# Will this change to a Trainium2 kernel pass its check?

The kernel runs 3 model parts in a row (pythia1b, helium, granmoe) on the 8 cores of one Trainium2 chip. It is written with Tile and Bass and kept as a source tree under src/, which a build step joins into one file. The check builds it, runs it in the instruction-level simulator with the race detector on, and compares the outputs with a reference. The source before the change passes.

## The change

~~~diff
--- a/src/common/store.py
+++ b/src/common/store.py
@@ -10,5 +10,5 @@
     k.sp.dma_start(out=k.outs[1].rearrange("(n p) d -> p n d", p=96), in_=k.a["rows_h"])
 def decoded(k):
     for i in range(4):
-        k.sp.dma_start(out=k.outs[2][:, 256 * i : 256 * i + 256], in_=k.a["g_out"][PADDED * i : PADDED * i + SEQS, :])
+        (k.sp, k.act)[i % 2].dma_start(out=k.outs[2][:, 256 * i : 256 * i + 256], in_=k.a["g_out"][PADDED * i : PADDED * i + SEQS, :])
 
--- a/src/granmoe/attend.py
+++ b/src/granmoe/attend.py
@@ -8,9 +8,11 @@
     k.bank(bank)
     k.hold(k.pe, k.q_ready)
     out = k.a.f32(bank, P, LANES, 48)
-    for pair in range(PAIRS):
-        q = k.a["g_q"][:, pair, :, :].rearrange("p a g -> p (a g)")
-        for lane in range(LANES):
+    for lane in range(LANES):
+        if lane == LANES - 1:
+            k.hold(k.pe, k.key_ready)
+        for pair in range(PAIRS):
+            q = k.a["g_q"][:, pair, :, :].rearrange("p a g -> p (a g)")
             keys = k.a["keys_t"][:, pair, ROWS * lane : ROWS * lane + P]
             last = k.pe.matmul(out[:, lane, 4 * pair : 4 * pair + 4], keys, q, start=True, stop=True)
     return k.done("pe", last)
--- a/src/granmoe/body.py
+++ b/src/granmoe/body.py
@@ -1,10 +1,9 @@
-from src.common.exchange import arrival, sent
+from src.common.exchange import sent
 from src.common.fold import rows_from_tiles
 from src.granmoe import attend, finish, project
 from src.helium import finish as h_finish
 def decode(k):
     k.act.preload_act_table_set("natural_log_exp_and_others")
-    k.hold(k.pe, arrival(k, "x"))
     squared = project.inputs(k, 0)
     project.root(k, 1, squared)
     project.keep(k, 2, project.products(k, 2))
--- a/src/granmoe/project.py
+++ b/src/granmoe/project.py
@@ -1,3 +1,4 @@
+from src.common.exchange import arrival
 from src.common.kit import ALU
 from src.common.norms import inverse_root
 from src.common.shapes import CORES, P
@@ -12,6 +13,7 @@
     out = k.a.f32(bank, P, TILES * SEQS)
     tiles = k.a["recv_y"].rearrange("p i (j t) -> p i j t", j=2)[:, 0:4, :, 168:192]
     k.pe.matmul(out.rearrange("p (i j t) -> p i j t", i=4, j=2), k.a["ident"], tiles, start=True, stop=False)
+    k.hold(k.pe, arrival(k, "x"))
     for r in range(CORES):
         last = k.pe.matmul(out, k.a["ident"], k.a["recv_x"][:, r, :], start=False, stop=r == CORES - 1)
     x = k.a["g_x"][:, :, :SEQS]
@@ -43,10 +45,10 @@
 def keep(k, bank, projected):
     out, mask = k.a.f32(bank, P, 4, SEQS), k.a["g_mask"]
     k.hold(k.dve, projected)
-    k.dve.tensor_tensor(k.a["g_q"], by_group(out[:, 0:2, :]), mask, ALU.mult)
+    k.q_ready = k.done("dve", k.dve.tensor_tensor(k.a["g_q"], by_group(out[:, 0:2, :]), mask, ALU.mult))
     k.hold(k.dve, k.keys_repeated)
     key = out[:, 2, :].rearrange("p (r a) -> p r a", a=2)
     k.settle("dve", k.dve.tensor_tensor(k.a["g_ktmp"], key, mask[:, :, :, 0], ALU.mult))
-    k.q_ready = k.done("dve", k.dve.tensor_tensor(k.a["keys_t"][:, :, PAST], k.a["g_ktmp"][:, :, 0], k.a["g_ktmp"][:, :, 1], ALU.add))
+    k.key_ready = k.done("dve", k.dve.tensor_tensor(k.a["keys_t"][:, :, PAST], k.a["g_ktmp"][:, :, 0], k.a["g_ktmp"][:, :, 1], ALU.add))
     k.release(bank, k.done("dve", k.dve.tensor_tensor(k.a["g_v"], out[:, 3, :], k.a["g_root"], ALU.mult)))
 
--- a/src/pythia1b/prompt.py
+++ b/src/pythia1b/prompt.py
@@ -9,15 +9,16 @@
     k.h_a_ready, k.h_m_ready, k.turned = [None] * 16, [None] * 16, []
     vectors.widen_biases(k)
     k.act.preload_act_table_set("natural_log_exp_and_others")
-    warm(k, 24)
+    warm(k, 40)
     norm.emit(k)
     vectors.spread_gains(k)
-    warm(k, 12)
+    warm(k, 18)
 def projections(k):
     filled = {}
     for n in spread.ROW_ORDER:
         for pair in range(2):
             filled[pair] = spread.transpose(k, n, pair)
+        warm(k, 4)
     for pair in range(8):
         spread.evacuate(k, pair, filled[pair])
         for d in (2 * pair, 2 * pair + 1):
~~~

## Review

The change moves the wait on arrival x, splits q_ready into q_ready and key_ready, reorders the score matmuls by lane, moves two stores to the act queue and adds warm matmuls. What does src/granmoe/project.py do before and after the moved wait, and where are g_q, keys_t and g_ktmp written?

~~~text
$ cat -n src/granmoe/project.py | sed -n '1,51p'
1	from src.common.kit import ALU
2	from src.common.norms import inverse_root
3	from src.common.shapes import CORES, P
4	from src.granmoe.config import PAIRS, PAST, SEQS, TILES, WIDTH
5	def by_group(ap):
6	    return ap.rearrange("p g (r a) -> p r a g", a=2)
7	def clear(k):
8	    k.pool.memset(k.a["g_x"], 0.0)
9	    k.cleared = k.settle("pool", k.pool.memset(k.a["g_mix"], 0.0))
10	def inputs(k, bank):
11	    k.bank(bank)
12	    out = k.a.f32(bank, P, TILES * SEQS)
13	    tiles = k.a["recv_y"].rearrange("p i (j t) -> p i j t", j=2)[:, 0:4, :, 168:192]
14	    k.pe.matmul(out.rearrange("p (i j t) -> p i j t", i=4, j=2), k.a["ident"], tiles, start=True, stop=False)
15	    for r in range(CORES):
16	        last = k.pe.matmul(out, k.a["ident"], k.a["recv_x"][:, r, :], start=False, stop=r == CORES - 1)
17	    x = k.a["g_x"][:, :, :SEQS]
18	    k.hold(k.dve, k.done("pe", last), k.cleared)
19	    k.x_ready = k.done("dve", k.dve.tensor_copy(x, out.rearrange("p (d t) -> p d t", t=SEQS)))
20	    k.release(bank, k.x_ready)
21	    k.hold(k.dve, k.x_ready)
22	    return k.done("dve", k.dve.tensor_tensor(k.a["g_sq"], x, x, ALU.mult))
23	def root(k, bank, squared):
24	    k.bank(bank)
25	    k.hold(k.pe, squared)
26	    out = k.a.f32(bank, P, SEQS)
27	    for d in range(TILES):
28	        last = k.pe.matmul(out, k.a["ones"], k.a["g_sq"][:, d, :], start=d == 0, stop=d == TILES - 1)
29	    k.hold(k.act, k.done("pe", last))
30	    rooted = inverse_root(k, k.a["g_root"], out, WIDTH, k.a["eps"])
31	    k.release(bank, rooted)
32	    k.hold(k.dve, rooted)
33	    root = k.a["g_root"].rearrange("p (r a) -> p r a", a=2).unsqueeze(3).broadcast_to([P, PAIRS, 2, 2])
34	    k.settle("dve", k.dve.tensor_tensor(k.a["g_mask"], k.a["parity"], root, ALU.mult))
35	def products(k, bank):
36	    k.bank(bank)
37	    k.hold(k.pe, k.x_ready)
38	    out = k.a.f32(bank, P, 4, SEQS)
39	    for slot, w in enumerate((k.a["f_q"][:, :, 0, :], k.a["f_q"][:, :, 1, :], k.a["f_k"], k.a["f_v"])):
40	        for d in range(TILES):
41	            last = k.pe.matmul(out[:, slot, :], w[:, d, :], k.a["g_x"][:, d, :SEQS], start=d == 0, stop=d == TILES - 1)
42	    return k.done("pe", last)
43	def keep(k, bank, projected):
44	    out, mask = k.a.f32(bank, P, 4, SEQS), k.a["g_mask"]
45	    k.hold(k.dve, projected)
46	    k.dve.tensor_tensor(k.a["g_q"], by_group(out[:, 0:2, :]), mask, ALU.mult)
47	    k.hold(k.dve, k.keys_repeated)
48	    key = out[:, 2, :].rearrange("p (r a) -> p r a", a=2)
49	    k.settle("dve", k.dve.tensor_tensor(k.a["g_ktmp"], key, mask[:, :, :, 0], ALU.mult))
50	    k.q_ready = k.done("dve", k.dve.tensor_tensor(k.a["keys_t"][:, :, PAST], k.a["g_ktmp"][:, :, 0], k.a["g_ktmp"][:, :, 1], ALU.add))
51	    k.release(bank, k.done("dve", k.dve.tensor_tensor(k.a["g_v"], out[:, 3, :], k.a["g_root"], ALU.mult)))
~~~

The change reorders the score matmuls in src/granmoe/attend.py. Which tiles do the score matmuls and the later steps read?

~~~text
$ cat -n src/granmoe/attend.py | sed -n '1,75p'
1	from concourse import bass_isa, mybir
2	from src.common.kit import ACT, ALU
3	from src.common.shapes import P
4	from src.granmoe.config import LANES, NEW, PADDED, PAIRS, ROWS, SCORE_SCALE, SEQS
5	def rows_of(lane):
6	    return ROWS if lane < LANES - 1 else NEW + 1
7	def scores(k, bank):
8	    k.bank(bank)
9	    k.hold(k.pe, k.q_ready)
10	    out = k.a.f32(bank, P, LANES, 48)
11	    for pair in range(PAIRS):
12	        q = k.a["g_q"][:, pair, :, :].rearrange("p a g -> p (a g)")
13	        for lane in range(LANES):
14	            keys = k.a["keys_t"][:, pair, ROWS * lane : ROWS * lane + P]
15	            last = k.pe.matmul(out[:, lane, 4 * pair : 4 * pair + 4], keys, q, start=True, stop=True)
16	    return k.done("pe", last)
17	def softmax(k, bank, scored):
18	    out, top, diff = k.a.f32(bank, P, LANES, 48), k.a["g_top"], k.a["g_diff"]
19	    k.hold(k.dve, scored)
20	    over_lanes = k.dve.tensor_reduce(top[:, 0, :], out.rearrange("p l n -> p n l"), axis=mybir.AxisListType.X, op=ALU.max)
21	    k.hold(k.pool, k.done("dve", over_lanes))
22	    k.hold(k.dve, k.done("pool", k.pool.partition_all_reduce(top[:, 1, :], top[:, 0, :], P, bass_isa.ReduceOp.max)))
23	    every = top[:, 1, :].unsqueeze(1).broadcast_to([P, LANES, 48])
24	    subtracted = k.done("dve", k.dve.tensor_tensor(diff, out, every, ALU.subtract))
25	    k.release(bank, subtracted)
26	    k.hold(k.act, subtracted)
27	    return k.done("act", k.act.activation(k.a["g_p"], diff, ACT.Exp, scale=SCORE_SCALE))
28	def sums(k, banks, powers):
29	    for bank in banks:
30	        k.bank(bank)
31	    k.hold(k.pe, powers)
32	    p, total, new = k.a["g_p"], k.a.f32(banks[0], P, 48), k.a.f32(banks[1], P, 48)
33	    for lane in range(LANES):
34	        rows = rows_of(lane)
35	        last = k.pe.matmul(total, k.a["ones"][:rows, :], p[:rows, lane, :], start=lane == 0, stop=lane == LANES - 1)
36	    summed = k.done("pe", last)
37	    weighed = k.done("pe", k.pe.matmul(new, k.a["pick_new"], p[: NEW + 1, LANES - 1, :], start=True, stop=True))
38	    tmp = k.a["g_tmp"]
39	    k.hold(k.dve, summed)
40	    k.settle("dve", k.dve.reciprocal(tmp[:, 0, :], total))
41	    k.dve.tensor_tensor(tmp[:, 0, :], tmp[:, 0, :], k.a["parity"].rearrange("p r a g -> p (r a g)"), ALU.mult)
42	    k.hold(k.dve, weighed)
43	    v = k.a["g_v"].unsqueeze(2).broadcast_to([P, SEQS, 2])
44	    both = k.dve.tensor_tensor(tmp[:, 1, :].rearrange("p (t g) -> p t g", g=2), new.rearrange("p (t g) -> p t g", g=2), v, ALU.mult)
45	    ready = k.done("dve", both)
46	    for bank in banks:
47	        k.release(bank, ready)
48	def mix(k, bank):
49	    k.bank(bank)
50	    k.hold(k.pe, k.values_made)
51	    out, p = k.a.f32(bank, P, 48), k.a["g_p"]
52	    for pair in range(PAIRS):
53	        for lane in range(LANES):
54	            rows = rows_of(lane)
55	            v, weights = k.a["v_past"][:rows, lane, P * pair : P * (pair + 1)], p[:rows, lane, 4 * pair : 4 * pair + 4]
56	            last = k.pe.matmul(out[:, 4 * pair : 4 * pair + 4], v, weights, start=lane == 0, stop=lane == LANES - 1)
57	    tmp = k.a["g_tmp"]
58	    k.hold(k.dve, k.done("pe", last), k.now("dve"))
59	    added = k.settle("dve", k.dve.tensor_tensor(tmp[:, 2, :], tmp[:, 1, :], out, ALU.add))
60	    k.release(bank, added)
61	    mixed = k.a["g_mix"][:, :PAIRS].rearrange("p r a g -> p (r a g)")
62	    return k.done("dve", k.dve.tensor_tensor(mixed, tmp[:, 2, :], tmp[:, 0, :], ALU.mult))
63	def output(k, bank, mixed):
64	    k.bank(bank)
65	    k.hold(k.pe, mixed, *k.stream.marks("g_wo"))
66	    out = k.a.f32(bank, P, 256)
67	    for i in range(4):
68	        for g in range(2):
69	            weights = k.a["g_mix"][:, :, :, g].rearrange("p r a -> p (r a)")
70	            rows, w = out[PADDED * i : PADDED * (i + 1), :], k.a["g_wo"][:, g, 256 * i : 256 * i + 256]
71	            last = k.pe.matmul(rows, weights, w, start=g == 0, stop=g == 1)
72	    k.hold(k.act, k.done("pe", last))
73	    kept = k.done("act", k.act.copy(k.a["g_part"], out))
74	    k.release(bank, kept)
75	    return kept
~~~

The line project.py 14 showed the first matmul reading recv_y ahead of the moved wait. Where over src/ are recv_y, recv_x, g_q, keys_t, g_ktmp, g_mask and q_ready named?

~~~text
$ grep -rnE 'recv_y|recv_x|g_q|keys_t|g_ktmp|g_mask|q_ready|keys_repeated|values_made' src
src/schedule.py:51:    exchange.gather(k, "y", exchange.flat(k.a["own_b"]), k.a["recv_y"], *k.folded_b)
src/schedule.py:66:    exchange.gather(k, "x", k.a["send_x"], k.a["recv_x"], *k.shared.values(), arrival(k, "rows_a"))
src/pythia1b/plan.py:30:    ("recv_y", "act", 39936, (P, 8, 2 * HALF), BF16, "down_b", "decode"),
src/pythia1b/second.py:14:    k.keys_transposed = [prepare.transpose_keys(k, group, bank) for group, bank in enumerate(KEY_BANKS)]
src/granmoe/project.py:13:    tiles = k.a["recv_y"].rearrange("p i (j t) -> p i j t", j=2)[:, 0:4, :, 168:192]
src/granmoe/project.py:16:        last = k.pe.matmul(out, k.a["ident"], k.a["recv_x"][:, r, :], start=False, stop=r == CORES - 1)
src/granmoe/project.py:34:    k.settle("dve", k.dve.tensor_tensor(k.a["g_mask"], k.a["parity"], root, ALU.mult))
src/granmoe/project.py:44:    out, mask = k.a.f32(bank, P, 4, SEQS), k.a["g_mask"]
src/granmoe/project.py:46:    k.dve.tensor_tensor(k.a["g_q"], by_group(out[:, 0:2, :]), mask, ALU.mult)
src/granmoe/project.py:47:    k.hold(k.dve, k.keys_repeated)
src/granmoe/project.py:49:    k.settle("dve", k.dve.tensor_tensor(k.a["g_ktmp"], key, mask[:, :, :, 0], ALU.mult))
src/granmoe/project.py:50:    k.q_ready = k.done("dve", k.dve.tensor_tensor(k.a["keys_t"][:, :, PAST], k.a["g_ktmp"][:, :, 0], k.a["g_ktmp"][:, :, 1], ALU.add))
src/granmoe/plan.py:14:    ("keys_t", "act", 49152, (P, PAIRS, COLUMNS), BF16, "fold", "decode"),
src/granmoe/plan.py:25:    ("g_mask", "w1", SMALL + 992, (P, PAIRS, 2, 2), F32, "hdown", "decode"),
src/granmoe/plan.py:26:    ("g_q", "w1", SMALL + 1184, (P, PAIRS, 2, 2), BF16, "hdown", "decode"),
src/granmoe/plan.py:27:    ("g_ktmp", "w1", SMALL + 1280, (P, PAIRS, 2), F32, "hdown", "decode"),
src/granmoe/prepare.py:29:    pairs = k.a["keys_t"][:, group * GROUP : (group + 1) * GROUP, :PAST]
src/granmoe/prepare.py:34:    k.keys_repeated = k.done("pool", k.pool.tensor_copy(k.a["keys_t"][:, :, PAST:], k.a["keys_t"][:, :, : COLUMNS - PAST]))
src/granmoe/prepare.py:41:    k.values_made = k.done("act", k.act.copy(k.a["v_past"][:ROWS, lane].rearrange("p (b e) -> p b e", b=SEQS), source))
src/granmoe/attend.py:9:    k.hold(k.pe, k.q_ready)
src/granmoe/attend.py:12:        q = k.a["g_q"][:, pair, :, :].rearrange("p a g -> p (a g)")
src/granmoe/attend.py:14:            keys = k.a["keys_t"][:, pair, ROWS * lane : ROWS * lane + P]
src/granmoe/attend.py:50:    k.hold(k.pe, k.values_made)
src/helium/body.py:18:        prepare.keep_keys(k, group, bank, k.keys_transposed[group])
src/helium/norm.py:8:    y, gain = k.a["recv_y"][:, i, j * HALF : (j + 1) * HALF], k.a["gains"][:, GAIN_H + d : GAIN_H + d + 1]
src/helium/norm.py:12:    y = k.a["recv_y"][:, cores, :].rearrange("p r (j t) -> p r j t", j=2)
src/helium/plan.py:18:    ("recv_x", "act", 33792, (P, 8, 192), BF16, "hdown", "decode"),
~~~

The grep showed src/schedule.py, likely the order of the steps across sections. Which section holds decode, and what precedes and follows it?

~~~text
$ cat -n src/schedule.py | sed -n '1,74p'
1	from src.common import consts, exchange, store, vectors
2	from src.common.exchange import arrival
3	from src.granmoe import body as g_body
4	from src.granmoe import finish as g_finish
5	from src.granmoe import load as g_load
6	from src.granmoe import prepare, project
7	from src.helium import body as h_body
8	from src.helium import load as h_load
9	from src.pythia1b import finish, load, prompt, second
10	def run(k):
11	    with k.open("constants"):
12	        consts.emit(k)
13	        prepare.constants(k)
14	    with k.open("stack") as section:
15	        layer_one(k)
16	        layer_two(k)
17	        layer_three(k)
18	        section.finish("w_o w_down", k.down_a_done)
19	        section.finish("x w_v w_q w_k h_a h_m", k.up_done)
20	        section.finish("w_gate", k.gate_up_done)
21	        store.rows_landed(k, section, "rows_b", "rows_b")
22	        store.rows_landed(k, section, "rows_a", "rows_a")
23	    store.prompt_rows(k, 1, "rows_b")
24	    store.prompt_rows(k, 0, "rows_a")
25	    with k.open("final") as section:
26	        store.rows_landed(k, section, "rows_h", "rows_h")
27	        g_finish.fold(k, 1)
28	        for name in k.ports:
29	            k.hold(k.pool, exchange.sent(k, name))
30	    store.helium_rows(k)
31	    store.decoded(k)
32	def layer_one(k):
33	    vectors.load_gains(k)
34	    projections = load.projections(k)
35	    k.stream.feed(load.prompt(k) + projections[:3])
36	    vectors.load_rest(k)
37	    k.stream.feed(projections[3:] + load.mlp(k) + g_load.projections(k))
38	    prompt.front(k)
39	    prompt.projections(k)
40	    k.stream.feed(h_load.gate_or_up(k, "w_gate", "w_gate"), k.k_filled)
41	    prompt.attention_and_up(k)
42	    k.hold(k.pool, k.softmax_done)
43	    prepare.fold_weights(k)
44	    exchange.signal(k, "ready", k.now("pool"))
45	    k.stream.feed(h_load.gate_or_up(k, "w_up", "h_up"), k.up_done)
46	    prompt.down_second_half(k)
47	    exchange.scatter_parts(k, "part_b", "send_b", "recv_b", *k.parts_b, arrival(k, "ready"))
48	    second.down_first_half(k, range(second.BEFORE))
49	    k.folded_b = finish.fold_on_pe(k, 1, "recv_b", "own_b", 4, arrival(k, "part_b"))
50	    k.stream.feed(g_load.past(k, "k_past", "k_past"), arrival(k, "part_b"))
51	    exchange.gather(k, "y", exchange.flat(k.a["own_b"]), k.a["recv_y"], *k.folded_b)
52	    second.down_first_half(k, range(second.BEFORE, 16))
53	    second.close(k)
54	    exchange.scatter_parts(k, "part_a", "send_a", "recv_a", *k.parts_a)
55	def layer_two(k):
56	    k.hold(k.pool, k.down_a_done)
57	    project.clear(k)
58	    prepare.clear_new_value(k)
59	    k.stream.feed(h_load.down(k) + g_load.past(k, "v_past", "v_stage") + g_load.output(k), arrival(k, "y"), k.keys_read, k.down_a_done)
60	    h_body.gate_and_up(k)
61	    prepare.repeat_keys(k)
62	    exchange.gather_rows(k, "rows_b", "piece_b", "rows_b", k.piece_b, arrival(k, "part_a"))
63	    exchange.gather_rows(k, "rows_a", "piece_a", "rows_a", k.piece_a)
64	    k.shared = {}
65	    h_body.down_tiles(k, range(8))
66	    exchange.gather(k, "x", k.a["send_x"], k.a["recv_x"], *k.shared.values(), arrival(k, "rows_a"))
67	    h_body.down_tiles(k, range(8, 16, 2))
68	    exchange.scatter_lane(k, "part_h0", "send_h", 0, "recv_h0", *k.parts_h, arrival(k, "x"))
69	    h_body.down_tiles(k, range(9, 16, 2))
70	    exchange.scatter_lane(k, "part_h1", "send_h", 1, "recv_h1", *k.parts_h)
71	def layer_three(k):
72	    g_body.decode(k)
73	    exchange.gather(k, "z", k.a["g_part"], k.a["recv_z"], k.part_z)
74	    exchange.gather_rows(k, "rows_h", "piece_h", "rows_h", k.piece_h)
~~~

prepare.py 34 showed pool copying keys_t columns from PAST on, which keep partly overwrites. What are PAST, ROWS, LANES and COLUMNS, so that each score window can be placed?

~~~text
$ cat -n src/granmoe/config.py | sed -n '1,14p'
1	SEQS = 24
2	PAIRS = 12
3	PAST = 320
4	LANES = 4
5	ROWS = 80
6	NEW = 80
7	COLUMNS = 368
8	HEAD = 64
9	TURNED = 32
10	TILES = 8
11	WIDTH = 1024
12	SCORE_SCALE = 0.125
13	RESIDUAL = 0.22
14	PADDED = 32
~~~

The grep showed keys_t sliced at prepare.py 29 and written at 34, and values_made set at 41. The early q_ready no longer follows keys_repeated. Which engines write keys_t, and with what marks can PE see those writes?

~~~text
$ cat -n src/granmoe/prepare.py | sed -n '1,62p'
1	from src.common.consts import diagonal
2	from src.common.kit import ALU
3	from src.common.shapes import P
4	from src.granmoe.config import COLUMNS, HEAD, LANES, NEW, PAST, ROWS, SEQS, TILES
5	from src.pythia1b.plan import GAIN_G
6	GROUP = 3
7	def constants(k):
8	    parity, pick = k.a["parity"], k.a["pick_new"]
9	    k.settle("pool", k.pool.memset(parity, 0.0))
10	    k.settle("pool", k.pool.memset(parity[0:64, :, 0, :], 1.0))
11	    k.settle("pool", k.pool.memset(parity[64:128, :, 1, :], 1.0))
12	    k.settle("pool", k.pool.memset(pick, 0.0))
13	    k.settle("pool", diagonal(k, pick, NEW, 1.0, step=0))
14	def transpose_keys(k, group, bank):
15	    k.bank(bank)
16	    k.hold(k.pe, k.loaded["k_past"])
17	    out = k.a.bf16(bank, P, GROUP, LANES, ROWS)
18	    for g in range(GROUP):
19	        for lane in range(LANES):
20	            for parity in range(2):
21	                b = 2 * (group * GROUP + g) + parity
22	                keys = k.a["k_past"][:, b, HEAD * lane : HEAD * (lane + 1)]
23	                half = out[HEAD * parity : HEAD * (parity + 1), g, lane, :]
24	                last = k.pe.transpose(half, keys, k.a["ident"][:ROWS, :ROWS])
25	    k.keys_read = k.done("pe", last)
26	    return k.keys_read
27	def keep_keys(k, group, bank, transposed):
28	    k.hold(k.dve, transposed)
29	    pairs = k.a["keys_t"][:, group * GROUP : (group + 1) * GROUP, :PAST]
30	    k.keys_made = k.done("dve", k.dve.tensor_copy(pairs, k.a.bf16(bank, P, GROUP, PAST)))
31	    k.release(bank, k.keys_made)
32	def repeat_keys(k):
33	    k.hold(k.pool, k.keys_made)
34	    k.keys_repeated = k.done("pool", k.pool.tensor_copy(k.a["keys_t"][:, :, PAST:], k.a["keys_t"][:, :, : COLUMNS - PAST]))
35	def clear_new_value(k):
36	    k.hold(k.pool, k.now("pool"))
37	    k.value_cleared = k.settle("pool", k.pool.memset(k.a["v_past"][64 : NEW + 1, LANES - 1, :], 0.0))
38	def sort_values(k, lane):
39	    k.hold(k.act, k.loaded["v_stage"], k.value_cleared)
40	    source = k.a["v_stage"].rearrange("p b (l e) -> p l b e", l=LANES)[:, lane]
41	    k.values_made = k.done("act", k.act.copy(k.a["v_past"][:ROWS, lane].rearrange("p (b e) -> p b e", b=SEQS), source))
42	def _turned(k, w, out):
43	    by_cos, by_sin = (k.a["f_tmp"][:, n, :].rearrange("p (d h e) -> p d h e", d=TILES, h=2) for n in range(2))
44	    for n, product in enumerate((by_cos, by_sin)):
45	        trig = k.a["g_trig"][:, n, :].unsqueeze(1).unsqueeze(1).broadcast_to([P, TILES, 2, 32])
46	        last = k.pool.tensor_tensor(product, w.rearrange("p d (h e) -> p d h e", h=2), trig, ALU.mult)
47	    k.settle("pool", last)
48	    c, s = by_cos, by_sin
49	    k.pool.tensor_tensor(c[:, :, 0, :], c[:, :, 0, :], s[:, :, 1, :], ALU.subtract)
50	    k.settle("pool", k.pool.tensor_tensor(c[:, :, 1, :], c[:, :, 1, :], s[:, :, 0, :], ALU.add))
51	    k.hold(k.pool, _gained(k, k.a["f_tmp"][:, 0, :].rearrange("p (d m) -> p d m", d=TILES), out))
52	def _gained(k, w, out):
53	    gain = k.a["gains"][:, GAIN_G : GAIN_G + TILES].unsqueeze(2).broadcast_to([P, TILES, HEAD])
54	    for copy in range(2):
55	        last = k.pool.tensor_tensor(out[:, :, copy * HEAD : (copy + 1) * HEAD], w, gain, ALU.mult)
56	    return k.done("pool", last)
57	def fold_weights(k):
58	    k.hold(k.pool, k.gains_made, k.loaded["g_wq"], k.loaded["g_wk"], k.loaded["g_wv"])
59	    for g in range(2):
60	        _turned(k, k.a["g_wq"][:, :, g * HEAD : (g + 1) * HEAD], k.a["f_q"][:, :, g, :])
61	    _turned(k, k.a["g_wk"], k.a["f_k"])
62	    _gained(k, k.a["g_wv"], k.a["f_v"])
~~~

The schedule showed the gate_and_up and down_tiles steps before decode. Does PE learn of y, of keys_t and of recv_y through marks in src/helium/body.py?

~~~text
$ cat -n src/helium/body.py | sed -n '1,41p'
1	from src.common.exchange import arrival, sent
2	from src.common.fold import rows_from_tiles
3	from src.granmoe import prepare
4	from src.helium import down, gate_up, norm
5	from src.pythia1b import finish
6	from src.pythia1b.second import KEY_BANKS
7	FOLD_AT = (1, 3)
8	SORT_AT = (2, 3, 4, 5)
9	def gate_and_up(k):
10	    k.act.preload_act_table_set("natural_log_exp_and_others")
11	    k.joined, k.squared = [None, None], [None, None]
12	    k.hold(k.act, arrival(k, "y"), sent(k, "part_b"))
13	    k.hold(k.dve, arrival(k, "y"))
14	    k.h_in_ready = [norm.scale_input(k, d) for d in range(16)]
15	    for half in range(2):
16	        norm.squares(k, half)
17	    for group, bank in enumerate(KEY_BANKS):
18	        prepare.keep_keys(k, group, bank, k.keys_transposed[group])
19	    for f in range(7):
20	        banks = (2 * (f % 2), 2 * (f % 2) + 1)
21	        gated, upped = gate_up.product(k, "w_gate", f, banks[0]), gate_up.product(k, "h_up", f, banks[1])
22	        if f == 0:
23	            norm.root(k, 3)
24	            k.act.preload_act_table_set("silu_and_others")
25	        gate_up.join(k, f, banks, gated, upped)
26	        if f == FOLD_AT[0]:
27	            opened = finish.residual(k, 0, 4)
28	            k.hold(k.dve, arrival(k, "part_a"))
29	        if f in FOLD_AT:
30	            folded = finish.fold_lane(k, FOLD_AT.index(f), "recv_a", "own_a", 4, opened)
31	        if f in SORT_AT:
32	            prepare.sort_values(k, SORT_AT.index(f))
33	    k.gate_up_done = k.now("pe")
34	    k.piece_a = rows_from_tiles(k, "own_a", "piece_a", 4, folded)
35	def down_tiles(k, tiles):
36	    k.hold(k.pe, *k.joined)
37	    for engine in (k.act, k.dve):
38	        k.hold(engine, sent(k, "part_b"))
39	    for n, d in enumerate(tiles):
40	        down.keep_part(k, d, 4 + n % 4, down.product(k, d, 4 + n % 4))
41	    k.parts_h = (k.now("act"), k.now("dve"))
~~~

Config puts the windows at 0-127, 80-207, 160-287 and 240-367 with PAST 320, so lane 3 alone reaches column PAST. The strided DVE write of keys_t now runs beside lanes 0 to 2. How finely does the detector compare accesses?

~~~text
$ grep -rnE '[Rr]ace.?[Dd]etect|overlap|bounding' lib/concourse
(library or docs, not printed)
~~~

The lib/ lines pointed to race_detector.pyi, line 46, which says byte overlap does not matter for some pair of accesses. Which accesses count as racing, and are strided ones compared exactly?

~~~text
$ cat -n lib/concourse/race_detector.pyi | sed -n '1,80p'
(library or docs, not printed)
~~~

race_detector.pyi takes AccessFootprint from memory_access_tracker. Whether strided writes are compared exactly was not shown. How does memory_access_tracker describe the footprint of a strided pattern?

~~~text
$ grep -rnE 'class |def |stride|interval|exact|hull|conservative|bytes' lib/concourse/memory_access_tracker.pyi
(library or docs, not printed)
~~~

The footprint keeps strides and shapes. PSUM bank 0 is now written in decode before the wait on x. Does src/helium/gate_up.py release bank 0 after its last readers?

~~~text
$ cat -n src/helium/gate_up.py | sed -n '1,24p'
1	from src.common.kit import ACT, ALU
2	from src.common.shapes import HALF, TILES, by_tile
3	from src.helium.config import tile_rows
4	def product(k, name, f, bank):
5	    rows, w = tile_rows(f), by_tile(k.a[name])
6	    k.bank(bank)
7	    out = k.a.f32(bank, rows, HALF)
8	    for d in range(TILES):
9	        k.hold(k.pe, k.h_in_ready[d], k.loaded[f"{name}{d // 4}"])
10	        last = k.pe.matmul(out, w[:, d, 128 * f : 128 * f + rows], k.a["h_in"][:, d, :], start=d == 0, stop=d == TILES - 1)
11	    return k.done("pe", last)
12	def join(k, f, banks, gated, upped):
13	    rows, slot = tile_rows(f), f % 2
14	    tmp, root = k.a[f"h_tmp{slot}"][:rows], k.a["h_root"][:rows]
15	    k.hold(k.dve, gated, k.root_ready, k.joined[slot])
16	    scaled = k.done("dve", k.dve.tensor_tensor(tmp[:, 0, :], k.a.f32(banks[0], rows, HALF), root, ALU.mult))
17	    k.release(banks[0], scaled)
18	    k.hold(k.act, scaled)
19	    silu = k.done("act", k.act.activation(tmp[:, 0, :], tmp[:, 0, :], ACT.Silu))
20	    k.hold(k.dve, upped)
21	    scaled = k.done("dve", k.dve.tensor_tensor(tmp[:, 1, :], k.a.f32(banks[1], rows, HALF), root, ALU.mult))
22	    k.release(banks[1], scaled)
23	    k.hold(k.dve, silu, scaled)
24	    k.joined[slot] = k.done("dve", k.dve.tensor_tensor(k.a["h_hid"][:rows, f, :], tmp[:, 0, :], tmp[:, 1, :], ALU.mult))
~~~

gate_up.py 16 to 22 release both banks after their DVE reads and line 9 makes PE wait on h_in_ready. Do the marks in src/helium/norm.py follow the act and dve waits for y, so that PE has y?

~~~text
$ cat -n src/helium/norm.py | sed -n '1,24p'
1	from src.common.kit import ACT, ALU
2	from src.common.norms import inverse_root
3	from src.common.shapes import CORES, HALF, P
4	from src.helium.config import WIDTH
5	from src.pythia1b.plan import GAIN_H
6	def scale_input(k, d):
7	    i, j = divmod(d, 2)
8	    y, gain = k.a["recv_y"][:, i, j * HALF : (j + 1) * HALF], k.a["gains"][:, GAIN_H + d : GAIN_H + d + 1]
9	    return k.done("dve", k.dve.tensor_scalar(k.a["h_in"][:, d, :], y, gain, None, ALU.mult))
10	def squares(k, half):
11	    cores = slice(4 * half, 4 * half + 4)
12	    y = k.a["recv_y"][:, cores, :].rearrange("p r (j t) -> p r j t", j=2)
13	    sq = k.a["h_sq"][:, cores]
14	    k.hold(k.dve, k.done("act", k.act.activation(sq, y, ACT.Square)))
15	    k.squared[half] = k.done("dve", k.dve.tensor_tensor(sq[:, :, 0, :], sq[:, :, 0, :], sq[:, :, 1, :], ALU.add))
16	def root(k, bank):
17	    k.bank(bank)
18	    out = k.a.f32(bank, P, HALF)
19	    for r in range(CORES):
20	        k.hold(k.pe, k.squared[r // 4])
21	        last = k.pe.matmul(out, k.a["ones"], k.a["h_sq"][:, r, 0, :], start=r == 0, stop=r == CORES - 1)
22	    k.hold(k.act, k.done("pe", last))
23	    k.root_ready = inverse_root(k, k.a["h_root"], out, WIDTH, k.a["eps"])
24	    k.release(bank, k.root_ready)
~~~

norm.py 9 marks DVE reads of recv_y that follow body.py 13, and gate_up.py 9 makes PE wait for those marks, so PE has y before decode. Does the changed kernel pass the check?

## Verdict

1. Altered: PE waits for x after the recv_y matmul; q_ready splits into q_ready and key_ready; scores run by lane; act issues two stores; warm runs longer.
2. recv_y: the x wait formerly stood before its PE read. Now helium/body.py 13 holds DVE for y, norm.py 9 marks DVE, and gate_up.py 9 makes PE wait on that. recv_x reads follow the moved wait. Closed.
3. Bank 0 written earlier: gate_up.py 17 releases it after the DVE read and project.py 11 still waits. Closed.
4. Heaviest risk, keys_t: windows start at 0, 80, 160, 240 and span 128 columns, so lanes 0 to 2 end before column 288, below PAST = 320. Their DVE writes (prepare.py 30) precede q_ready on DVE's count. Lane 3 waits for key_ready, behind keys_repeated (project.py 47). The footprint stub keeps strides and shapes, so interleaved columns likely do not count as shared. Each score has its own start and stop; scored marks the final matmul.
5. Likely outcome: passes.

Forecast: passes.

## The check

~~~text
tile_stack_pythia1b_helium_granmoe.py: 41 modules, 1362 lines
Relative error of output 0 in the simulator: 4.123e-03
Relative error of output 1 in the simulator: 4.886e-03
Relative error of output 2 in the simulator: 4.886e-03
1 passed
~~~

## What the pass rests on

The run printed 1 passed with relative errors up to 4.886e-03, so the forecast held. The split of q_ready leaves the wait on key_ready as what orders the lane 3 scores behind the DVE write of column PAST in keys_t. Does the check fail when that wait goes?

The wait on key_ready in src/granmoe/attend.py makes PE wait, before the lane 3 scores, for the DVE write of column PAST = 320 of keys_t. The lane 3 window starts at 80 * 3 = 240 and spans 128 columns, so it holds that column. Without the wait the DVE mark that PE holds here is q_ready, set two tensor_tensor calls earlier, and nothing orders the DVE write against the lane 3 reads. The race detector should report a RaceCondition on keys_t between a DVE write and a PE matmul read.

~~~diff
--- a/src/granmoe/attend.py
+++ b/src/granmoe/attend.py
@@ -9,8 +9,6 @@
     k.hold(k.pe, k.q_ready)
     out = k.a.f32(bank, P, LANES, 48)
     for lane in range(LANES):
-        if lane == LANES - 1:
-            k.hold(k.pe, k.key_ready)
         for pair in range(PAIRS):
             q = k.a["g_q"][:, pair, :, :].rearrange("p a g -> p (a g)")
             keys = k.a["keys_t"][:, pair, ROWS * lane : ROWS * lane + P]
~~~

The build should succeed and the run should stop with a RaceCondition on keys_t, between the DVE tensor_tensor that writes column PAST and a PE matmul of lane 3 that reads it.

~~~text
tile_stack_pythia1b_helium_granmoe.py: 41 modules, 1360 lines
E   concourse.bass_interp.WorkerRaceCondition: Worker process crashed during simulation: 1 (exit code 1), 2 (exit code 1), 3 (exit code 1), 4 (exit code 1), 5 (exit code 1), 6 (exit code 1), 7 (exit code 1), 8 (exit code 1)
E   Worker 1 raised bass_rust.RaceCondition: Single-core race (core 0)
E   READ(timed_kernel/keys_t_1546) without proper synchronization with prior op WRITE(timed_kernel/keys_t_1546) which is Pool instruction #47, but this READ is only synchronized with Pool instructions through #46.
E   Prior Instruction I-1929 :  PL TensorCopy wait:S[count_dve]>=84 out=[dt.bfloat16@timed_kernel/keys_t_1546_set+320:[[4416, 128], [368, 12], [1, 48]]] in=[dt.bfloat16@timed_kernel/keys_t_1546_set:[[4416, 128], [368, 12], [1, 48]]]  update:S[count_pool]++1 layer=timed_kernel
E   Current Instruction I-2236 :  PE Matmult out=[dt.float32@bank3_set+144:[[512, 128], [1, 4]]] in=[dt.bfloat16@timed_kernel/g_q_2190_set:[[48, 128], [1, 4]], dt.bfloat16@timed_kernel/keys_t_1546_set+240:[[4416, 128], [1, 128]]] start_tensor_calc=True stop_tensor_calc=True tile_size=(128, 128) tile_position=(0, 0)  layer=timed_kernel
E   Prior WRITE AP: PhysicalAccessPattern(ap=[[4416, 128], [368, 12], [1, 48]], offset=320, dtype=dt.bfloat16, dynamic_ap_info=None, memref='timed_kernel/keys_t_1546', memsetref='timed_kernel/keys_t_1546_set', shape_register=None, bass_ap=None)
E   Current READ AP: PhysicalAccessPattern(ap=[[4416, 128], [1, 128]], offset=240, dtype=dt.bfloat16, dynamic_ap_info=None, memref='timed_kernel/keys_t_1546', memsetref='timed_kernel/keys_t_1546_set', shape_register=None, bass_ap=None)
E   Shadow view of prior WRITE:1277
E   Shadow view of current READ:1798
E   Prior Instruction Traceback:
E     File "test_sim_stack_pythia1b_helium_granmoe.py", line 1161, in test_tile_stack_pythia1b_helium_granmoe
E       _rtest()
E     File "test_sim_stack_pythia1b_helium_granmoe.py", line 867, in test_tile_stack_pythia1b_helium_granmoe
E       _ret = tile_stack_pythia1b_helium_granmoe_kernel(tc, ins, outs)
E     File "src/main.py:23, in tile_stack_pythia1b_helium_granmoe_kernel
E       schedule__run(k)
E     File "src/schedule.py:16, in schedule__run
E       schedule__layer_two(k)
E     File "src/schedule.py:61, in schedule__layer_two
E       granmoe_prepare__repeat_keys(k)
E     File "src/granmoe/prepare.py:34, in granmoe_prepare__repeat_keys
E       k.keys_repeated = k.done("pool", k.pool.tensor_copy(k.a["keys_t"][:, :, granmoe_config__PAST:], k.a["keys_t"][:, :, : granmoe_config__COLUMNS - granmoe_config__PAST]))
E   Current Instruction Traceback:
E     File "test_sim_stack_pythia1b_helium_granmoe.py", line 1161, in test_tile_stack_pythia1b_helium_granmoe
E       _rtest()
E     File "test_sim_stack_pythia1b_helium_granmoe.py", line 867, in test_tile_stack_pythia1b_helium_granmoe
E       _ret = tile_stack_pythia1b_helium_granmoe_kernel(tc, ins, outs)
E     File "src/main.py:23, in tile_stack_pythia1b_helium_granmoe_kernel
E       schedule__run(k)
E     File "src/schedule.py:17, in schedule__run
E       schedule__layer_three(k)
E     File "src/schedule.py:72, in schedule__layer_three
E       granmoe_body__decode(k)
E     File "src/granmoe/body.py:10, in granmoe_body__decode
E       powers = granmoe_attend__softmax(k, 3, granmoe_attend__scores(k, 3))
E     File "src/granmoe/attend.py:15, in granmoe_attend__scores
E       last = k.pe.matmul(out[:, lane, 4 * pair : 4 * pair + 4], keys, q, start=True, stop=True)
E   caused by RuntimeError: in instruction I-2236: OpDebugInfo(OpDebugInfoData { op_name: None, tensorizer_id: None, filename: Some("tile_stack_pythia1b_helium_granmoe.py"), lineno: Some(433), bass_funcname: Some("granmoe_attend__scores"), kernel_name: Some("test_tile_stack_pythia1b_helium_granmoe:timed_kernel"), 
E   (The other workers' errors are in this exception's `raised`, and on stderr.)
1 failed
~~~

## Why

In src/granmoe/attend.py the keys_t windows start at 0, 80, 160 and 240 and span 128 columns, so lanes 0 to 2 end below PAST = 320. Before lane 3, PE waits for key_ready, which project.py marks after DVE's wait on keys_repeated. With the wait on key_ready removed, the run failed with a RaceCondition on keys_t. The runs do not isolate the moved x wait, the warm matmuls or the act-queue stores.

The try's forecast slipped at the writer: it named DVE's column write, but worker 1 reported Pool's copy from prepare.py 34, columns 320 to 367, which the removed wait had also ordered.

The lane 3 scores passed where PE first waited for the mark on DVE's column PAST write, itself behind keys_repeated, and raced with Pool's copy where that wait was missing.

Read before the verdict: src/granmoe/project.py:1-51, src/granmoe/attend.py:1-75, src/schedule.py:1-74, src/granmoe/config.py:1-14, src/granmoe/prepare.py:1-62, src/helium/body.py:1-41, lib/concourse/race_detector.pyi:1-80, src/helium/gate_up.py:1-24, src/helium/norm.py:1-24.
